# Will this change to a Trainium2 kernel pass its check?

The kernel runs 3 model parts in a row (unet, mamba780, pythia1b) on the 8 cores of one Trainium2 chip. It is written with Tile and Bass and kept as a source tree under src/, which a build step joins into one file. The check builds it, runs it in the instruction-level simulator with the race detector on, and compares the outputs with a reference. The source before the change passes.

## The change

~~~diff
--- a/src/common/groupnorm.py
+++ b/src/common/groupnorm.py
@@ -18,14 +18,35 @@
     v.wait_ge(dv, at + 5)
     v.tensor_tensor(lo[:, two], mv[:, two], hi[:, two], ALU.subtract).then_inc(dv, 1)
     k.pe.wait_ge(dv, at + 6)
-    bank = k.ps[6]
+    sums(k, a)
+def sums(k, a):
+    hi, lo, bank = k.sb["gn_hi"], k.sb["gn_lo"], k.ps[6]
     for b in range(2):
         block = k.sb["groups"][:, (2 * a + b) * 128 : (2 * a + b + 1) * 128]
         for term in (hi, lo):
-            mm = k.pe.matmul(bank[:, 2 * b : 2 * b + 2], block, term[:, two], start=(a + b == 0 and term is hi),
+            mm = k.pe.matmul(bank[:, 2 * b : 2 * b + 2], block, term[:, 2 * a : 2 * a + 2], start=(a + b == 0 and term is hi),
                              stop=(a == 1 and term is lo), skip_group_check=True)
     if a:
         mm.then_inc(k.sem("gn.pe"), 1)
+def moments_both(k, n, src0, src1):
+    v, dv, at = k.dve, k.sem("gn.dv"), DVE_STEPS * n
+    st, mv, hi, lo = (k.sb[x] for x in ("gn_st", "gn_mv", "gn_hi", "gn_lo"))
+    for a, src in enumerate((src0, src1)):
+        v.bn_stats(st[:, 6 * a : 6 * a + 6], src).then_inc(dv, 1)
+    for a in range(2):
+        v.wait_ge(dv, at + 1 + a)
+        v.bn_aggr(mv[:, 2 * a : 2 * a + 2], st[:, 6 * a : 6 * a + 6]).then_inc(dv, 1)
+    for a in range(2):
+        mean, var = mv[:, 2 * a : 2 * a + 1], mv[:, 2 * a + 1 : 2 * a + 2]
+        v.wait_ge(dv, at + 3 + a)
+        v.scalar_tensor_tensor(var, mean, mean, var, ALU.mult, ALU.add).then_inc(dv, 1)
+    v.wait_ge(dv, at + 6)
+    v.tensor_copy(hi[:], mv[:]).then_inc(dv, 1)
+    v.wait_ge(dv, at + 7)
+    v.tensor_tensor(lo[:], mv[:], hi[:], ALU.subtract).then_inc(dv, 5)
+    k.pe.wait_ge(dv, at + 12)
+    for a in range(2):
+        sums(k, a)
 def combine(k, n, gain, bias, shift):
     v, dv, at = k.dve, k.sem("gn.dv"), DVE_STEPS * n + 12
     gm, sc, bi, ms = (k.sb[x] for x in ("gn_gm", "gn_sc", "gn_bi", "gn_ms"))
--- a/src/unet/conv.py
+++ b/src/unet/conv.py
@@ -1,8 +1,9 @@
 from src.common.exchange import PIECES, arrival, gather160
-from src.common.groupnorm import DVE_STEPS, combine, moments
+from src.common.groupnorm import DVE_STEPS, combine, moments, moments_both
 from src.common.kernel import ACT, ALU, BF
 from src.common.stream import RING, TURN, ring
 from src.unet.config import B1, B2, BA, CHUNKS, COL, CUT, G1, G2, GA, S1, S2, ZERO
+from src.unet import load
 from src.unet.plan import L_C1, L_C2
 def convolve(k, c, w, first, g, wide, fold):
     pe, cv = k.pe, k.sem("un.cv")
@@ -42,11 +43,12 @@
 def block1(k):
     s, vec, v, a = k.sb, k.sb["vec"], k.dve, k.act
     wide, fold = k.ps[0][:].bitcast(BF)[:, 0:512], k.ps[1][:].bitcast(BF)[:, 0:128]
-    v.wait_ge(k.sem("in.dv"), 5)
-    moments(k, 0, 0, wide, vec[:, ZERO])
-    moments(k, 0, 1, fold, vec[:, ZERO])
+    v.wait_ge(k.sem("in.pe"), 1)
+    k.pe.wait_ge(k.sem("in.grp"), 1)
+    moments_both(k, 0, wide, fold)
+    load.first_vectors(k)
     combine(k, 0, vec[:, G1], vec[:, B1], vec[:, ZERO])
-    a.wait_ge(k.sem("gn.dv"), 7)
+    a.wait_ge(k.sem("gn.dv"), 2)
     a.copy(s["x0"][:], wide)
     a.copy(s["x1"][:], fold)
     activate(k, 0, wide, fold, ACT.Silu)
@@ -56,7 +58,7 @@
 def block2(k):
     vec, v, cv = k.sb["vec"], k.dve, k.sem("un.cv")
     wide, fold = k.ps[4][:], k.ps[5][:, 0:128]
-    v.wait_ge(k.sem("in.dv"), 10)
+    v.wait_ge(k.sem("in.dv"), 9)
     for a, src in enumerate((wide, fold)):
         v.wait_ge(cv, 1 + a)
         moments(k, 1, a, src, vec[:, S1])
--- a/src/unet/load.py
+++ b/src/unet/load.py
@@ -11,11 +11,15 @@
     k.pool.remote_dma_hostgen_rebase()
     k.sp.dma_start(out=s["xt"][:], in_=ins["unet_x"].rearrange("(i p) c -> p i c", p=128)).then_inc(ld, 16)
     k.sp.dma_start(out=s["groups_f"][:], in_=table[:, 128:640]).then_inc(k.sem("in.g"), 16)
-    for i, name in enumerate(VECTORS):
+    for i, name in enumerate(VECTORS[:2]):
+        k.act.dma_start(out=s["vrow"][i : i + 1, :], in_=ins[f"unet_{name}"].unsqueeze(0)).then_inc(k.sem("in.v1"), 16)
+    load_table(k, SILU)
+    k.act.wait_ge(k.sem("in.g"), 16)
+    k.act.copy(s["groups"][:], s["groups_f"][:]).then_inc(k.sem("in.grp"), 1)
+    for i, name in enumerate(VECTORS[2:], 2):
         row = ins[f"unet_{name}"]
         row = row if name == "time" else row.unsqueeze(0)
-        k.act.dma_start(out=s["vrow"][i : i + 1, :], in_=row).then_inc(k.sem("in.v1") if i < 2 else lv, 16)
-    load_table(k, SILU)
+        k.act.dma_start(out=s["vrow"][i : i + 1, :], in_=row).then_inc(lv, 16)
     odd = k.rank(k.act) % 2
     for i, x in enumerate("qk"):
         row = ins[f"unet_b_{x}"].unsqueeze(0)
@@ -41,29 +45,30 @@
         v.memset(s[g][:, :, COL + POS : COL + POS + 1], 0.0)
     v.wait_ge(ld, 32)
     v.tensor_copy(s["eye_bf"][:], s["eye"][:]).then_inc(dv, 1)
-    v.wait_ge(k.sem("in.v1"), 32)
-    four(k, 2).then_inc(dv, 1)
-    wide, fold, cols, eye = k.ps[0][:].bitcast(BF), k.ps[1][:].bitcast(BF), k.ps[2][:].bitcast(BF), s["eye_bf"]
+    wide, fold, eye = k.ps[0][:].bitcast(BF), k.ps[1][:].bitcast(BF), s["eye_bf"]
     pe.wait_ge(dv, 1)
     for i in range(4):
         pe.transpose(wide[:, 128 * i : 128 * i + 128], s["xt"][:, i, 0:128], eye[:])
     for i in range(4):
         mm = pe.transpose(fold[32 * i : 32 * i + 32, 0:128], s["xt"][:, i, 128:160], eye[:], tile_position=(0, 32 * i))
     mm.then_inc(tp, 1)
+def first_vectors(k):
+    s, v, pe, dv, tp = k.sb, k.dve, k.pe, k.sem("in.dv"), k.sem("in.pe")
+    cols, eye = k.ps[2][:].bitcast(BF), s["eye_bf"]
+    v.wait_ge(k.sem("in.v1"), 32)
+    four(k, 2).then_inc(dv, 1)
     pe.wait_ge(dv, 2)
     pe.transpose(cols[:, 0:2], s["vrow"][0:2, 0:128], eye[0:2, 0:2])
     pe.transpose(cols[:, 16:18], s["vrow4"][0:2], eye[0:2, 0:2]).then_inc(tp, 1)
     v.wait_ge(tp, 2)
     for tile in range(2):
         v.tensor_copy(s["vec"][:, 0:2, tile], cols[:, 16 * tile : 16 * tile + 2]).then_inc(dv, 1)
-    v.wait_ge(k.sem("in.g"), 16)
-    v.tensor_copy(s["groups"][:], s["groups_f"][:]).then_inc(dv, 1)
 def vectors(k):
     s, v, pe, dv, tp = k.sb, k.dve, k.pe, k.sem("in.dv"), k.sem("in.pe")
     cols, eye = k.ps[2][:].bitcast(BF), s["eye_bf"]
     v.wait_ge(k.sem("in.v"), 16 * (NV - 2 + 8))
     four(k, NV).then_inc(dv, 1)
-    pe.wait_ge(dv, 6)
+    pe.wait_ge(dv, 5)
     pe.transpose(cols[:, 0:NV], s["vrow"][0:NV, 0:128], eye[0:NV, 0:NV])
     pe.transpose(cols[:, 16 : 16 + NV], s["vrow4"][0:NV], eye[0:NV, 0:NV])
     pe.transpose(cols[:, 32:36], s["brow"][:], eye[0:4, 0:4])
@@ -73,7 +78,7 @@
         v.tensor_copy(s["vec"][:, 2:NV, tile], cols[:, 16 * tile + 2 : 16 * tile + NV]).then_inc(dv, 1)
     v.tensor_copy(s["bcol"][:], cols[:, 32:36])
     v.tensor_copy(s["bvb"][:], k.ps[3][:, 0:160]).then_inc(dv, 1)
-    v.wait_ge(dv, 9)
+    v.wait_ge(dv, 8)
     v.tensor_scalar(s["bcol"][:, 0:2], s["bcol"][:, 0:2], 0.125, None, ALU.mult)
     v.tensor_tensor(s["vec"][:, S1], s["vec"][:, S1], s["vec"][:, TIME], ALU.add).then_inc(dv, 1)
 
--- a/src/unet/qkv.py
+++ b/src/unet/qkv.py
@@ -50,7 +50,7 @@
             mm.then_inc(k.sem("un.v"), 1)
 def evacuate(k):
     s, a, v, qa, qd = k.sb, k.act, k.dve, k.sem("un.qa"), k.sem("un.qd")
-    a.wait_ge(k.sem("in.dv"), 10)
+    a.wait_ge(k.sem("in.dv"), 9)
     a.wait_ge(k.sem("un.q1"), 1)
     a.activation(s["q0"][:], k.ps[0][:], ACT.Identity, bias=s["bcol"][:, 0:1], scale=0.125).then_inc(qa, 1)
     a.wait_ge(k.sem("un.k2"), 1)
~~~

## Review

The diff replaces two calls of moments with moments_both, adds then_inc(dv, 5), and moves the wait of the scalar engine from 7 to 2. How do moments, combine and the step constant count gn.dv, and which tiles do they read and write in src/common/groupnorm.py?

~~~text
$ cat -n src/common/groupnorm.py | sed -n '1,60p'
1	from src.common.kernel import ALU
2	DVE_STEPS = 19
3	EPS, SIZE = 1e-6, 40
4	def moments(k, n, a, src, shift):
5	    v, dv, at = k.dve, k.sem("gn.dv"), DVE_STEPS * n + 6 * a
6	    st, mv, hi, lo = k.sb["gn_st"][:, 6 * a : 6 * a + 6], k.sb["gn_mv"], k.sb["gn_hi"], k.sb["gn_lo"]
7	    two = slice(2 * a, 2 * a + 2)
8	    mean, var = mv[:, 2 * a : 2 * a + 1], mv[:, 2 * a + 1 : 2 * a + 2]
9	    v.bn_stats(st, src).then_inc(dv, 1)
10	    v.wait_ge(dv, at + 1)
11	    v.bn_aggr(mv[:, two], st).then_inc(dv, 1)
12	    v.wait_ge(dv, at + 2)
13	    v.tensor_tensor(mean, mean, shift[:, a : a + 1], ALU.add).then_inc(dv, 1)
14	    v.wait_ge(dv, at + 3)
15	    v.scalar_tensor_tensor(var, mean, mean, var, ALU.mult, ALU.add).then_inc(dv, 1)
16	    v.wait_ge(dv, at + 4)
17	    v.tensor_copy(hi[:, two], mv[:, two]).then_inc(dv, 1)
18	    v.wait_ge(dv, at + 5)
19	    v.tensor_tensor(lo[:, two], mv[:, two], hi[:, two], ALU.subtract).then_inc(dv, 1)
20	    k.pe.wait_ge(dv, at + 6)
21	    bank = k.ps[6]
22	    for b in range(2):
23	        block = k.sb["groups"][:, (2 * a + b) * 128 : (2 * a + b + 1) * 128]
24	        for term in (hi, lo):
25	            mm = k.pe.matmul(bank[:, 2 * b : 2 * b + 2], block, term[:, two], start=(a + b == 0 and term is hi),
26	                             stop=(a == 1 and term is lo), skip_group_check=True)
27	    if a:
28	        mm.then_inc(k.sem("gn.pe"), 1)
29	def combine(k, n, gain, bias, shift):
30	    v, dv, at = k.dve, k.sem("gn.dv"), DVE_STEPS * n + 12
31	    gm, sc, bi, ms = (k.sb[x] for x in ("gn_gm", "gn_sc", "gn_bi", "gn_ms"))
32	    mean, e2 = gm[:, 0:4:2], gm[:, 1:4:2]
33	    v.wait_ge(k.sem("gn.pe"), n + 1)
34	    v.tensor_scalar(gm[:], k.ps[6][:, 0:4], 1.0 / SIZE, None, ALU.mult).then_inc(dv, 1)
35	    v.wait_ge(dv, at + 1)
36	    v.tensor_tensor(sc[:], mean, mean, ALU.mult).then_inc(dv, 1)
37	    v.wait_ge(dv, at + 2)
38	    v.scalar_tensor_tensor(sc[:], e2, EPS, sc[:], ALU.add, ALU.subtract).then_inc(dv, 1)
39	    k.pool.wait_ge(dv, at + 3)
40	    k.pool.tensor_tensor(sc[:], sc[:], k.sb["neghalf"][:, 0:2], ALU.pow).then_inc(k.sem("gn.pool"), 1)
41	    v.tensor_tensor(ms[:], shift, mean, ALU.subtract).then_inc(dv, 1)
42	    v.wait_ge(k.sem("gn.pool"), n + 1)
43	    v.tensor_tensor(sc[:], sc[:], gain, ALU.mult).then_inc(dv, 1)
44	    v.wait_ge(dv, at + 5)
45	    for a in range(2):
46	        v.scalar_tensor_tensor(bi[:, a : a + 1], ms[:, a : a + 1], sc[:, a : a + 1], bias[:, a : a + 1], ALU.mult, ALU.add).then_inc(dv, 1)
~~~

In the diff moments_both adds 2+2+2+1+5=12 to gn.dv, the base that combine at line 30 of the listing expects. Hazards opened: other waiters on renumbered in.dv; readers or memory of groups and groups_f; vec read in combine; registration of in.grp; the name load in the joined build. From the semaphores and tiles of the diff: which lines of src/ name them?

~~~text
$ grep -rnE 'in\.(dv|g|grp|pe|v1|v)"|gn\.(dv|pe)"|"groups|groups_f|"gn_|def sem|first_vectors|import load|load\.' src
src/schedule.py:12:    load.dmas(k)
src/schedule.py:15:    load.turn(k)
src/schedule.py:19:    load.vectors(k)
src/common/groupnorm.py:5:    v, dv, at = k.dve, k.sem("gn.dv"), DVE_STEPS * n + 6 * a
src/common/groupnorm.py:6:    st, mv, hi, lo = k.sb["gn_st"][:, 6 * a : 6 * a + 6], k.sb["gn_mv"], k.sb["gn_hi"], k.sb["gn_lo"]
src/common/groupnorm.py:23:        block = k.sb["groups"][:, (2 * a + b) * 128 : (2 * a + b + 1) * 128]
src/common/groupnorm.py:28:        mm.then_inc(k.sem("gn.pe"), 1)
src/common/groupnorm.py:30:    v, dv, at = k.dve, k.sem("gn.dv"), DVE_STEPS * n + 12
src/common/groupnorm.py:31:    gm, sc, bi, ms = (k.sb[x] for x in ("gn_gm", "gn_sc", "gn_bi", "gn_ms"))
src/common/groupnorm.py:33:    v.wait_ge(k.sem("gn.pe"), n + 1)
src/common/kernel.py:20:    def sem(self, name):
src/unet/plan.py:6:    ("groups", (P, 512), BF, "CONST", 512),
src/unet/plan.py:7:    ("groups_f", (P, 512), F32, "UA", 14944),
src/unet/plan.py:28:    ("gn_st", (P, 12), F32, "UA", 7072),
src/unet/plan.py:29:    ("gn_mv", (P, 4), F32, "UA", 7136),
src/unet/plan.py:30:    ("gn_gm", (P, 4), F32, "UA", 7168),
src/unet/plan.py:31:    ("gn_hi", (P, 4), BF, "CONST", 1536),
src/unet/plan.py:32:    ("gn_lo", (P, 4), BF, "CONST", 1568),
src/unet/plan.py:33:    ("gn_ms", (P, 2), F32, "CONST", 1600),
src/unet/plan.py:34:    ("gn_sc", (P, 2), F32, "UA", 7200),
src/unet/plan.py:35:    ("gn_bi", (P, 2), F32, "UA", 7232),
src/unet/conv.py:35:    a.wait_ge(k.sem("gn.dv"), DVE_STEPS * n + 18)
src/unet/conv.py:36:    a.activation(s["h0"][:], src0, func, bias=s["gn_bi"][:, 0:1], scale=s["gn_sc"][:, 0:1]).then_inc(h, 1)
src/unet/conv.py:37:    a.wait_ge(k.sem("gn.dv"), DVE_STEPS * n + 19)
src/unet/conv.py:38:    a.activation(s["h1"][:], src1, func, bias=s["gn_bi"][:, 1:2], scale=s["gn_sc"][:, 1:2]).then_inc(h, 1)
src/unet/conv.py:45:    v.wait_ge(k.sem("in.dv"), 5)
src/unet/conv.py:49:    a.wait_ge(k.sem("gn.dv"), 7)
src/unet/conv.py:59:    v.wait_ge(k.sem("in.dv"), 10)
src/unet/load.py:8:    s, ins, ld, lv = k.sb, k.ins, k.sem("in.x"), k.sem("in.v")
src/unet/load.py:13:    k.sp.dma_start(out=s["groups_f"][:], in_=table[:, 128:640]).then_inc(k.sem("in.g"), 16)
src/unet/load.py:17:        k.act.dma_start(out=s["vrow"][i : i + 1, :], in_=row).then_inc(k.sem("in.v1") if i < 2 else lv, 16)
src/unet/load.py:33:    ld, dv, tp = k.sem("in.x"), k.sem("in.dv"), k.sem("in.pe")
src/unet/load.py:44:    v.wait_ge(k.sem("in.v1"), 32)
src/unet/load.py:59:    v.wait_ge(k.sem("in.g"), 16)
src/unet/load.py:60:    v.tensor_copy(s["groups"][:], s["groups_f"][:]).then_inc(dv, 1)
src/unet/load.py:62:    s, v, pe, dv, tp = k.sb, k.dve, k.pe, k.sem("in.dv"), k.sem("in.pe")
src/unet/load.py:64:    v.wait_ge(k.sem("in.v"), 16 * (NV - 2 + 8))
src/unet/qkv.py:53:    a.wait_ge(k.sem("in.dv"), 10)
~~~

The list shows the in.dv waiters: load.py, conv.py:45 and 59, qkv.py:53; groups_f lies in UA at 14944 per src/unet/plan.py:7, gn_st at 7072. The listed load.py lines leave open the full queue order. In src/unet/load.py, what stands ahead on each engine, where is vec ZERO set, and what do turn and vectors wait for?

~~~text
$ cat -n src/unet/load.py | sed -n '1,80p'
1	from concourse import bass
2	from src.common.kernel import ALU, BF
3	from src.common.tables import SILU, load_table
4	from src.common.consts import first_table
5	from src.unet.config import COL, POS, S1, TIME, VECTORS, ZERO
6	NV = len(VECTORS)
7	def dmas(k):
8	    s, ins, ld, lv = k.sb, k.ins, k.sem("in.x"), k.sem("in.v")
9	    table = k.nc.inline_tensor(first_table(), name="first_table")
10	    k.act.dma_start(out=s["eye"][:], in_=table[:, 0:128]).then_inc(ld, 16)
11	    k.pool.remote_dma_hostgen_rebase()
12	    k.sp.dma_start(out=s["xt"][:], in_=ins["unet_x"].rearrange("(i p) c -> p i c", p=128)).then_inc(ld, 16)
13	    k.sp.dma_start(out=s["groups_f"][:], in_=table[:, 128:640]).then_inc(k.sem("in.g"), 16)
14	    for i, name in enumerate(VECTORS):
15	        row = ins[f"unet_{name}"]
16	        row = row if name == "time" else row.unsqueeze(0)
17	        k.act.dma_start(out=s["vrow"][i : i + 1, :], in_=row).then_inc(k.sem("in.v1") if i < 2 else lv, 16)
18	    load_table(k, SILU)
19	    odd = k.rank(k.act) % 2
20	    for i, x in enumerate("qk"):
21	        row = ins[f"unet_b_{x}"].unsqueeze(0)
22	        k.act.dma_start(out=s["brow"][2 * i : 2 * i + 1, :], in_=row[:, bass.ds(odd * 192, 128)]).then_inc(lv, 16)
23	        for half in (0, 64):
24	            k.act.dma_start(out=s["brow"][2 * i + 1 : 2 * i + 2, half : half + 64], in_=row[:, 128:192]).then_inc(lv, 16)
25	    row = ins["unet_b_v"].unsqueeze(0)
26	    k.act.dma_start(out=s["brv"][:, 0:128], in_=row[:, bass.ds(odd * 192, 128)]).then_inc(lv, 16)
27	    k.act.dma_start(out=s["brv"][:, 128:160], in_=row[:, bass.ds(odd * 32 + 128, 32)]).then_inc(lv, 16)
28	def four(k, n):
29	    src = k.sb["vrow"][0:n, 128:160].unsqueeze(1).to_broadcast([n, 4, 32])
30	    return k.dve.tensor_copy(k.sb["vrow4"][0:n].rearrange("p (j c) -> p j c", j=4), src)
31	def turn(k):
32	    s, v, pe = k.sb, k.dve, k.pe
33	    ld, dv, tp = k.sem("in.x"), k.sem("in.dv"), k.sem("in.pe")
34	    v.memset(s["ones_bf"][:], 1.0)
35	    v.memset(s["inv64"][:], 1.0 / 64)
36	    v.memset(s["neghalf"][:], -0.5)
37	    v.memset(s["warm"][:], 0.0)
38	    v.memset(s["vec"][:, ZERO, :], 0.0)
39	    for g in ("gA", "gB"):
40	        v.memset(s[g][:, :, COL - 1 : COL], 0.0)
41	        v.memset(s[g][:, :, COL + POS : COL + POS + 1], 0.0)
42	    v.wait_ge(ld, 32)
43	    v.tensor_copy(s["eye_bf"][:], s["eye"][:]).then_inc(dv, 1)
44	    v.wait_ge(k.sem("in.v1"), 32)
45	    four(k, 2).then_inc(dv, 1)
46	    wide, fold, cols, eye = k.ps[0][:].bitcast(BF), k.ps[1][:].bitcast(BF), k.ps[2][:].bitcast(BF), s["eye_bf"]
47	    pe.wait_ge(dv, 1)
48	    for i in range(4):
49	        pe.transpose(wide[:, 128 * i : 128 * i + 128], s["xt"][:, i, 0:128], eye[:])
50	    for i in range(4):
51	        mm = pe.transpose(fold[32 * i : 32 * i + 32, 0:128], s["xt"][:, i, 128:160], eye[:], tile_position=(0, 32 * i))
52	    mm.then_inc(tp, 1)
53	    pe.wait_ge(dv, 2)
54	    pe.transpose(cols[:, 0:2], s["vrow"][0:2, 0:128], eye[0:2, 0:2])
55	    pe.transpose(cols[:, 16:18], s["vrow4"][0:2], eye[0:2, 0:2]).then_inc(tp, 1)
56	    v.wait_ge(tp, 2)
57	    for tile in range(2):
58	        v.tensor_copy(s["vec"][:, 0:2, tile], cols[:, 16 * tile : 16 * tile + 2]).then_inc(dv, 1)
59	    v.wait_ge(k.sem("in.g"), 16)
60	    v.tensor_copy(s["groups"][:], s["groups_f"][:]).then_inc(dv, 1)
61	def vectors(k):
62	    s, v, pe, dv, tp = k.sb, k.dve, k.pe, k.sem("in.dv"), k.sem("in.pe")
63	    cols, eye = k.ps[2][:].bitcast(BF), s["eye_bf"]
64	    v.wait_ge(k.sem("in.v"), 16 * (NV - 2 + 8))
65	    four(k, NV).then_inc(dv, 1)
66	    pe.wait_ge(dv, 6)
67	    pe.transpose(cols[:, 0:NV], s["vrow"][0:NV, 0:128], eye[0:NV, 0:NV])
68	    pe.transpose(cols[:, 16 : 16 + NV], s["vrow4"][0:NV], eye[0:NV, 0:NV])
69	    pe.transpose(cols[:, 32:36], s["brow"][:], eye[0:4, 0:4])
70	    pe.matmul(k.ps[3][:, 0:160], s["ones_bf"][0:1, :], s["brv"][:]).then_inc(tp, 1)
71	    v.wait_ge(tp, 3)
72	    for tile in range(2):
73	        v.tensor_copy(s["vec"][:, 2:NV, tile], cols[:, 16 * tile + 2 : 16 * tile + NV]).then_inc(dv, 1)
74	    v.tensor_copy(s["bcol"][:], cols[:, 32:36])
75	    v.tensor_copy(s["bvb"][:], k.ps[3][:, 0:160]).then_inc(dv, 1)
76	    v.wait_ge(dv, 9)
77	    v.tensor_scalar(s["bcol"][:, 0:2], s["bcol"][:, 0:2], 0.125, None, ALU.mult)
78	    v.tensor_tensor(s["vec"][:, S1], s["vec"][:, S1], s["vec"][:, TIME], ALU.add).then_inc(dv, 1)
~~~

The list shows groups at CONST 512 and groups_f at UA 14944, both 512 columns wide, in src/unet/plan.py:6-7, without showing who else lies at those bytes. In src/unet/plan.py, which other tiles lie on the bytes of groups_f, groups, vrow, vec and the gn tiles?

~~~text
$ cat -n src/unet/plan.py | sed -n '1,70p'
1	from concourse import bass
2	from src.common.kernel import BF, F32, P
3	from src.unet.config import CHUNKS, MINE, PITCH
4	PLAN = [
5	    ("eye", (P, 128), F32, "CONST", 0),
6	    ("groups", (P, 512), BF, "CONST", 512),
7	    ("groups_f", (P, 512), F32, "UA", 14944),
8	    ("eye_bf", (P, 128), BF, "CONST", 2560),
9	    ("ones_bf", (P, 128), BF, "CONST", 2816),
10	    ("wc1", (P, CHUNKS, 3, MINE), BF, "UW", 0),
11	    ("wc2", (P, CHUNKS, 3, MINE), BF, "UW", 9600),
12	    ("wq", (P, CHUNKS, 192), BF, "UW", 19200),
13	    ("wk", (P, CHUNKS, 192), BF, "UW", 23040),
14	    ("wv", (P, CHUNKS, MINE), BF, "UW", 26880),
15	    ("wo", (P, CHUNKS, MINE), BF, "UW", 30080),
16	    ("gA", (P, CHUNKS, PITCH), BF, "UG", 0),
17	    ("gB", (P, CHUNKS, PITCH), BF, "UG", 11520),
18	    ("xt", (P, 4, MINE), BF, "UA", 0),
19	    ("x0", (P, 512), BF, "UA", 1280),
20	    ("x1", (P, 128), BF, "UA", 2304),
21	    ("xn0", (P, 512), F32, "UA", 2560),
22	    ("xn1", (P, 128), F32, "UA", 4608),
23	    ("h0", (P, 512), BF, "UA", 5120),
24	    ("h1", (P, 128), BF, "UA", 6144),
25	    ("vrow", (16, MINE), BF, "UA", 6400),
26	    ("vrow4", (16, 128), BF, "UA", 6720),
27	    ("vec", (P, 11, 2), F32, "UA", 6976),
28	    ("gn_st", (P, 12), F32, "UA", 7072),
29	    ("gn_mv", (P, 4), F32, "UA", 7136),
30	    ("gn_gm", (P, 4), F32, "UA", 7168),
31	    ("gn_hi", (P, 4), BF, "CONST", 1536),
32	    ("gn_lo", (P, 4), BF, "CONST", 1568),
33	    ("gn_ms", (P, 2), F32, "CONST", 1600),
34	    ("gn_sc", (P, 2), F32, "UA", 7200),
35	    ("gn_bi", (P, 2), F32, "UA", 7232),
36	    ("brow", (4, 128), BF, "UA", 7264),
37	    ("brv", (1, MINE), BF, "UA", 7520),
38	    ("bcol", (P, 4), F32, "UA", 7840),
39	    ("bvb", (P, MINE), F32, "UA", 7872),
40	    ("q0", (P, 512), BF, "UA", 8512),
41	    ("k0", (P, 512), BF, "UA", 9536),
42	    ("qs", (P, 256), BF, "UA", 10560),
43	    ("ks", (P, 512), BF, "UA", 11072),
44	    ("v0", (P, 4, MINE), BF, "UA", 12096),
45	    ("negm", (P, 3, 4), BF, "UA", 13376),
46	    ("mrow", (P, 512), BF, "UA", 13408),
47	    ("mrowc", (P, 256), BF, "UA", 14432),
48	    ("rec0", (P, 512), F32, "UA", 14944),
49	    ("rec1", (P, 128), F32, "UA", 16992),
50	    ("inv64", (P, 128), BF, "CONST", 3072),
51	    ("warm", (P, 512), BF, "MA", 26496),
52	    ("neghalf", (P, 128), F32, "CONST", 3456),
53	    ("pt", (P, 2, 4, 512), BF, "UG", 0),
54	    ("ptc", (P, 4, 512), BF, "MA", 12288),
55	    ("yT", (P, CHUNKS, 384), BF, "YT", 0),
56	]
57	L_C1, L_C2, EARLY, L_Q, L_QS, L_K, L_KS, L_V, L_VS, L_O = 0, 3, 6, 7, 8, 9, 10, 11, 12, 13
58	LOADS = 14
59	def _rows(dst, src):
60	    by = src.rearrange("(r q) n -> r q n", q=160)
61	    return [(dst[:, 0:8], src.rearrange("(r q) n -> q r n", q=160)[0:128])] + [(dst[:, 8 + h], by[:, 128 + h : 160 : 2]) for h in range(2)]
62	def loads(k):
63	    s, w = k.sb, {x: k.ins[f"unet_w_{x}"] for x in ("c1", "c2", "q", "k", "v", "o")}
64	    odd = k.rank(k.sp) % 2
65	    out = [_rows(s[f"w{c}"][:, :, j], w[c][j]) for c in ("c1", "c2") for j in range(3)]
66	    for x in "qk":
67	        out.append(_rows(s[f"w{x}"][:, :, 0:128], w[x][:, bass.ds(odd * 192, 128)]))
68	        out.append(_rows(s[f"w{x}"][:, :, 128:192], w[x][:, 128:192]))
69	    out.append(_rows(s["wv"][:, :, 0:128], w["v"][:, bass.ds(odd * 192, 128)]))
70	    out.append(_rows(s["wv"][:, :, 128:160], w["v"][:, bass.ds(odd * 32 + 128, 32)]))
~~~

The list shows src/schedule.py calling load.dmas at line 12, load.turn at 15 and load.vectors at 19, so the name load is already used there. In src/schedule.py, in which order are the pieces issued around block1, and what precedes it on the engines?

~~~text
$ cat -n src/schedule.py | sed -n '1,50p'
1	from src.common import arena, stream
2	from src.common.exchange import PIECES, arrival, on_rank0_wait, sends_done
3	from src.common.kernel import BF
4	from src.common.warm import warm
5	from src.common.tables import EXP, GELU, SILU, load_table
6	from src.mamba import conv as m_conv, decay, gate, norm, output as m_output, plan as mamba, prep, proj, rows, ssd
7	from src.pythia import attention as p_attention, ffn, norm as p_norm, output as p_output, plan as pythia, prep as p_prep, qkv as p_qkv
8	from src.unet import attention, conv, load, output, plan as unet
9	def after_gather(k, n):
10	    k.sp.wait_ge(arrival(k, n, "B"), 16 * (n // 2 + 1))
11	def unet_layer(k):
12	    load.dmas(k)
13	    weights = unet.loads(k)
14	    stream.issue(k, 0, weights[0 : unet.L_C2 + 1])
15	    load.turn(k)
16	    prep.columns_begin(k)
17	    prep.masks(k)
18	    conv.block1(k)
19	    load.vectors(k)
20	    k.act.wait_ge(arrival(k, 0, "B"), 16)
21	    prep.dmas(k)
22	    warm(k, 12, k.ps[7])
23	    conv.convolve1(k)
24	    after_gather(k, 0)
25	    stream.issue(k, unet.L_C2 + 1, weights[unet.L_C2 + 1 : 6])
26	    stream.issue(k, pythia.L_KP, pythia.early(k))
27	    stream.issue(k, unet.L_Q, weights[6:9])
28	    conv.block2(k)
29	    after_gather(k, 1)
30	    stream.issue(k, unet.L_KS, weights[9:])
31	    warm(k, 12, k.ps[0])
32	    conv.convolve2(k)
33	    conv.block3(k)
34	    p_prep.dmas(k)
35	    after_gather(k, 2)
36	    stream.issue(k, mamba.L_Z, mamba.loads(k))
37	    stream.issue(k, mamba.L_O, mamba.output_loads(k))
38	    prep.columns(k, k.ps[7])
39	    prep.diagonals(k)
40	    warm(k, 14, k.ps[5])
41	    attention.run(k)
42	    conv.send(k, 3, "gB", 256)
43	    prep.gains(k)
44	    prep.repeats(k)
45	    k.pe.wait_ge(k.sem("un.h"), 8)
46	    p_prep.columns(k, k.ps[5])
47	    p_prep.keys(k, (k.ps[0], k.ps[1]))
48	    output.project(k)
49	    warm(k, 16, k.ps[7])
50	def mamba_layer(k, y0):
~~~

src/schedule.py:15-19 puts prep.columns_begin and prep.masks between turn and block1; src/unet/plan.py:48 puts rec0 on groups_f; src/unet/load.py:38 zeroes ZERO. Hazards added: first_vectors now comes after that prep, and bank 2 or UA could be used there. From schedule lines 16-17, what do these functions in src/mamba/prep.py write, read and await?

~~~text
$ cat -n src/mamba/prep.py | sed -n '1,75p'
1	from src.common.consts import pick_table, second_table
2	from src.common.kernel import ALU, BF
3	from src.common.stream import RING, TURN, ring
4	from src.mamba.config import DT_END, FOLD, MASK
5	from src.mamba.plan import L_BC, L_BCX, L_DT, L_DTX, L_U, L_UX, L_Z, L_ZX, vectors
6	NVEC = 13
7	def columns_begin(k):
8	    k.dve.memset(k.sb["prow"][:], 0.0)
9	    k.dve.memset(k.sb["mvrow"][:], 0.0).then_inc(k.sem("mp.dv"), 1)
10	def dmas(k):
11	    ld = k.sem("mp.ld")
12	    table = k.nc.inline_tensor(second_table(), name="second_table")
13	    pick = k.nc.inline_tensor(pick_table(), name="pick_table")
14	    k.act.wait_ge(k.sem("mp.dv"), 1)
15	    for dst, src, slow in vectors(k):
16	        k.act.dma_start(out=dst, in_=src, allow_slow_non_contiguous=slow).then_inc(ld, 16)
17	    k.act.dma_start(out=k.sb["tri"][:], in_=table[:, :]).then_inc(ld, 16)
18	    k.act.dma_start(out=k.sb["pickx"][:], in_=pick[:, :]).then_inc(ld, 16)
19	def masks(k):
20	    k.pool.memset(k.sb["ones_f"][:], 1.0)
21	    m = k.sb["mask_f"][:].rearrange("p (i t) -> p i t", i=4)
22	    k.pool.memset(m, 0.0).then_inc(k.sem("mp.pool"), 1)
23	    k.pool.wait_ge(k.sem("mp.pool"), 1)
24	    k.pool.affine_select(m, m, pattern=[[0, 4], [1, 128]], compare_op=ALU.is_ge, fill=MASK, base=0, channel_multiplier=-1).then_inc(k.sem("mp.pool"), 1)
25	def columns(k, bank):
26	    s, pe, v, tp, dv = k.sb, k.pe, k.dve, k.sem("mp.pe"), k.sem("mp.dv")
27	    eye, b = s["eye_bf"], bank[:].bitcast(BF)
28	    pe.wait_ge(k.sem("mp.ld"), 16 * (NVEC + 2))
29	    pe.transpose(b[:, 0:17], s["mvrow"][:], eye[0:17, 0:17])
30	    for m in range(5):
31	        pe.transpose(b[:, 32 + 4 * m : 36 + 4 * m], s["trow"][:, 128 * m : 128 * m + 128], eye[0:4, 0:4])
32	    pe.matmul(bank[:, 64:82], s["ones_bf"][0:1, :], s["brow3"][:]).then_inc(tp, 1)
33	    v.memset(s["wcol"][:], 1.0)
34	    v.wait_ge(tp, 1)
35	    v.wait_ge(k.sem("mp.pool"), 2)
36	    v.tensor_copy(s["mask4"][:], s["mask_f"][:]).then_inc(dv, 1)
37	    v.tensor_copy(s["gcol"][:], b[:, 0:17]).then_inc(dv, 1)
38	    v.tensor_copy(s["tapc"][:], b[:, 32:52]).then_inc(dv, 1)
39	    v.tensor_copy(s["b18"][:], bank[:, 64:82]).then_inc(dv, 1)
40	    v.wait_ge(dv, 5)
41	    v.tensor_copy(s["skc"][0:64, :], s["b18"][0:64, 12:18:2])
42	    v.tensor_copy(s["skc"][64:128, :], s["b18"][64:128, 13:18:2]).then_inc(dv, 1)
43	    v.wait_ge(dv, 6)
44	    v.memset(s["wcol"][:, 0:1], 2.0)
45	    v.memset(s["wcol"][0:96, 1:2], 2.0)
46	    v.memset(s["wcol"][0:16, 8:10], 2.0)
47	    v.tensor_copy(s["tri_bf"][:], s["tri"][:])
48	    v.tensor_copy(s["pick"][:], s["pickx"][:]).then_inc(dv, 1)
49	def diagonals(k):
50	    s, v = k.sb, k.dve
51	    v.wait_ge(k.sem("mp.dv"), 7)
52	    for i in range(20):
53	        v.tensor_scalar(s["dg"][:, i], s["eye_bf"][:], s["tapc"][:, i : i + 1], None, ALU.mult)
54	    for m in range(3):
55	        mm = v.tensor_scalar(s["dskip"][:, m], s["eye_bf"][:], s["skc"][:, m : m + 1], None, ALU.mult)
56	    mm.then_inc(k.sem("mp.dv"), 1)
57	def gains(k):
58	    s, v = k.sb, k.dve
59	    for i in (L_Z, L_ZX, L_U, L_UX, L_BC, L_BCX, L_DT, L_DTX):
60	        v.wait_ge(ring(k, i), TURN * (i // RING + 1))
61	    for ch in range(10):
62	        w = s["win"][:, ch, 0:DT_END]
63	        v.tensor_scalar(w, w, s["gcol"][:, ch : ch + 1], None, ALU.mult).then_inc(k.sem("mp.w"), 1)
64	def repeats(k):
65	    s, v = k.sb, k.dve
66	    v.wait_ge(k.sem("mp.w"), 10)
67	    for ch, x, rows in FOLD:
68	        w = s["win"][0:rows, ch, 0:DT_END]
69	        v.scalar_tensor_tensor(w, s["win"][0:rows, x, 0:DT_END], s["gcol"][0:rows, x : x + 1], w, ALU.mult, ALU.add).then_inc(k.sem("mp.w"), 1)
~~~

src/unet/load.py:18 has load_table after the old row DMAs on the scalar engine, and conv.py:49 lists the moved wait. From the diff's block1 hunk, what do activate, block1 and block2 in src/unet/conv.py read and wait for, and does anything there overwrite banks 0, 1, 2 or 6?

~~~text
$ cat -n src/unet/conv.py | sed -n '1,75p'
1	from src.common.exchange import PIECES, arrival, gather160
2	from src.common.groupnorm import DVE_STEPS, combine, moments
3	from src.common.kernel import ACT, ALU, BF
4	from src.common.stream import RING, TURN, ring
5	from src.unet.config import B1, B2, BA, CHUNKS, COL, CUT, G1, G2, GA, S1, S2, ZERO
6	from src.unet.plan import L_C1, L_C2
7	def convolve(k, c, w, first, g, wide, fold):
8	    pe, cv = k.pe, k.sem("un.cv")
9	    def taps(chunks, a, b, begin, end):
10	        for j in range(3):
11	            i = first + j
12	            pe.wait_ge(ring(k, i), TURN * (i // RING + 1))
13	            for ch in chunks:
14	                at = COL - 1 + j
15	                mm = pe.matmul(wide[:, a:b], w[:, ch, j, 0:128], g[:, ch, at + a : at + b], start=(begin and j + ch == 0),
16	                               stop=(end and j == 2 and ch == 7), skip_group_check=True)
17	        return mm
18	    pe.wait_ge(arrival(k, c, "A"), 16)
19	    taps(range(8), 0, 256, True, False)
20	    pe.wait_ge(arrival(k, c, "F"), 32)
21	    taps((8, 9), 0, 512, False, False)
22	    pe.wait_ge(arrival(k, c, "B"), 16)
23	    taps(range(8), 256, 512, False, True).then_inc(cv, 1)
24	    for j in range(3):
25	        for ch in range(CHUNKS):
26	            for q in range(4):
27	                at = COL - 1 + j + 128 * q
28	                mm = pe.matmul(fold[32 * q : 32 * q + 32, 0:128], w[:, ch, j, 128:160], g[:, ch, at : at + 128],
29	                               start=(j + ch == 0), stop=(j * CHUNKS + ch == 29), tile_position=(0, 32 * q))
30	    mm.then_inc(cv, 1)
31	def activate(k, n, src0, src1, func):
32	    s, a, h = k.sb, k.act, k.sem("un.h")
33	    if n:
34	        a.wait_ge(k.sem("agl"), PIECES * n)
35	    a.wait_ge(k.sem("gn.dv"), DVE_STEPS * n + 18)
36	    a.activation(s["h0"][:], src0, func, bias=s["gn_bi"][:, 0:1], scale=s["gn_sc"][:, 0:1]).then_inc(h, 1)
37	    a.wait_ge(k.sem("gn.dv"), DVE_STEPS * n + 19)
38	    a.activation(s["h1"][:], src1, func, bias=s["gn_bi"][:, 1:2], scale=s["gn_sc"][:, 1:2]).then_inc(h, 1)
39	def send(k, n, buf, cut):
40	    k.pool.wait_ge(k.sem("un.h"), 2 * n + 2)
41	    gather160(k, n, k.sb[buf], COL, k.sb["h0"][:], k.sb["h1"], cut)
42	def block1(k):
43	    s, vec, v, a = k.sb, k.sb["vec"], k.dve, k.act
44	    wide, fold = k.ps[0][:].bitcast(BF)[:, 0:512], k.ps[1][:].bitcast(BF)[:, 0:128]
45	    v.wait_ge(k.sem("in.dv"), 5)
46	    moments(k, 0, 0, wide, vec[:, ZERO])
47	    moments(k, 0, 1, fold, vec[:, ZERO])
48	    combine(k, 0, vec[:, G1], vec[:, B1], vec[:, ZERO])
49	    a.wait_ge(k.sem("gn.dv"), 7)
50	    a.copy(s["x0"][:], wide)
51	    a.copy(s["x1"][:], fold)
52	    activate(k, 0, wide, fold, ACT.Silu)
53	    send(k, 0, "gA", CUT)
54	def convolve1(k):
55	    convolve(k, 0, k.sb["wc1"], L_C1, k.sb["gA"], k.ps[4], k.ps[5])
56	def block2(k):
57	    vec, v, cv = k.sb["vec"], k.dve, k.sem("un.cv")
58	    wide, fold = k.ps[4][:], k.ps[5][:, 0:128]
59	    v.wait_ge(k.sem("in.dv"), 10)
60	    for a, src in enumerate((wide, fold)):
61	        v.wait_ge(cv, 1 + a)
62	        moments(k, 1, a, src, vec[:, S1])
63	    combine(k, 1, vec[:, G2], vec[:, B2], vec[:, S1])
64	    activate(k, 1, wide, fold, ACT.Silu)
65	    send(k, 1, "gB", CUT)
66	def convolve2(k):
67	    convolve(k, 1, k.sb["wc2"], L_C2, k.sb["gB"], k.ps[2], k.ps[3])
68	def block3(k):
69	    s, vec, v, cv, dv = k.sb, k.sb["vec"], k.dve, k.sem("un.cv"), k.sem("un.res")
70	    v.wait_ge(k.sem("un.h"), 2)
71	    for a, (out, bank, x) in enumerate((("xn0", k.ps[2][:], "x0"), ("xn1", k.ps[3][:, 0:128], "x1"))):
72	        v.wait_ge(cv, 3 + a)
73	        v.scalar_tensor_tensor(s[out][:], bank, vec[:, S2, a : a + 1], s[x][:], ALU.add, ALU.add).then_inc(dv, 1)
74	        v.wait_ge(dv, 1 + a)
75	        moments(k, 2, a, s[out][:], vec[:, ZERO])
~~~

The grep placed sem at src/common/kernel.py:20, without its body. The diff adds the name in.grp and uses the attribute sem. In src/common/kernel.py, does sem create any new name, and is there a limit or a list?

~~~text
$ cat -n src/common/kernel.py | sed -n '1,60p'
1	from concourse import mybir
2	BF, F32 = mybir.dt.bfloat16, mybir.dt.float32
3	ACT = mybir.ActivationFunctionType
4	ALU = mybir.AluOpType
5	AXIS = mybir.AxisListType
6	P = 128
7	CORES = 8
8	class Placed(dict):
9	    touched = frozenset()
10	    def __getitem__(self, name):
11	        self.touched = self.touched | {name}
12	        return super().__getitem__(name)
13	class Kernel:
14	    def __init__(self, tc, ins, outs):
15	        nc = tc.nc
16	        self.tc, self.nc = tc, nc
17	        self.ins, self.outs = {n: x[:] for n, x in ins.items()}, [x[:] for x in outs]
18	        self.pe, self.act, self.dve, self.pool, self.sp = nc.tensor, nc.scalar, nc.vector, nc.gpsimd, nc.sync
19	        self.sb, self.ps, self.sems, self._rank = Placed(), Placed(), {}, {}
20	    def sem(self, name):
21	        if name not in self.sems:
22	            self.sems[name] = self.tc.alloc_semaphore(name.replace(".", "_"))
23	        return self.sems[name]
24	    def rank(self, eng):
25	        if id(eng) not in self._rank:
26	            self._rank[id(eng)] = eng.partition_id()
27	        return self._rank[id(eng)]
~~~

src/common/kernel.py:20-23 allocates any new name, and the prep and conv lines write neither bank 2 nor 6 before block1's sums. src/mamba/prep.py:8-9 has the vector engine clear prow and mvrow right after turn, which in the diff no longer awaits in.pe or in.g. Where do prow, mvrow, mask_f, ones_f lie?

~~~text
$ grep -rnE '"(prow|mvrow|mask_f|ones_f|UA|UG|UW|MA|CONST|YT)"|VECTORS *=|ZERO\b.*=|\bG1\b.*=' src
src/mamba/output.py:64:    pe.matmul(bank_s[:, 0:LAST], s["ones_f"][0:LAST, :], s["dgs"][:]).then_inc(k.sem("mo.pe24"), 1)
src/mamba/decay.py:32:    pe.matmul(bank[:, 18:36], s["ones_f"][:], s["da"][:]).then_inc(k.sem("md.pe"), 1)
src/mamba/plan.py:7:PLAN = pack("CONST", 4096, [("tri", (P, 128), F32), ("ones_f", (P, 128), F32), ("mask4", (P, 512), BF), ("mask_f", (P, 512), F32)])
src/mamba/plan.py:9:PLAN += pack("CONST", 1632, [("tri_bf", (P, 128), BF), ("dah", (P, 18), BF), ("dal", (P, 18), BF), ("gT24", (P, 3, 32), BF)])
src/mamba/plan.py:11:PLAN += pack("UG", 0, [("rx", (ROWS, 3, CH), BF), ("r24", (96, 2, CH), BF), ("link", (P, 384), BF), ("put2", (P, 2, 128), BF), ("pb", (P, 2, CH), BF),
src/mamba/plan.py:13:PLAN += pack("UG", 9216, [("yb", (P, 3, 512), BF)])
src/mamba/plan.py:14:PLAN += pack("UG", 15360, [("p24", (96, 512), BF)])
src/mamba/plan.py:15:PLAN += pack("MA", 7680, [("rb", (P, 3, CH), BF)])
src/mamba/plan.py:16:PLAN += pack("UA", 6400, [
src/mamba/plan.py:19:PLAN += pack("UA", 19456, [("wcol", (P, 10), BF), ("pick", (P, 80), BF)])
src/mamba/plan.py:20:PLAN += pack("UA", 2560, [("xrow", (LAST, CH), BF), ("xres", (P, 12, LAST), BF)])
src/mamba/plan.py:21:PLAN += pack("MA", 0, [("sq", (P, CHUNKS, 384), BF)])
src/mamba/plan.py:22:PLAN += pack("MA", 0, [("sz", (P, 3, MINE), BF), ("mg", (P, 3, MINE), BF), ("gT", (P, 3, 384), BF), ("sqj", (P, MINE), BF)])
src/mamba/plan.py:23:PLAN += pack("MA", 7680, [("Rb", (P, 384), F32), ("uS", (P, 5, 392), BF), ("valT", (P, 3, 384), BF), ("putT", (P, 384), BF), ("getT", (P, 384), BF)])
src/mamba/plan.py:24:PLAN += pack("MA", 16992, [
src/mamba/plan.py:25:    ("dg", (P, 20, 128), BF), ("dskip", (P, 3, 128), BF), ("mvrow", (17, 128), BF), ("trow", (4, 640), BF), ("brow3", (1, 18), BF),
src/mamba/plan.py:30:PLAN += pack("UG", 12288, [("pb2", (P, CH), BF)])
src/mamba/plan.py:52:    g, r = ins["g_a"], s["mvrow"]
src/mamba/prep.py:8:    k.dve.memset(k.sb["prow"][:], 0.0)
src/mamba/prep.py:9:    k.dve.memset(k.sb["mvrow"][:], 0.0).then_inc(k.sem("mp.dv"), 1)
src/mamba/prep.py:20:    k.pool.memset(k.sb["ones_f"][:], 1.0)
src/mamba/prep.py:21:    m = k.sb["mask_f"][:].rearrange("p (i t) -> p i t", i=4)
src/mamba/prep.py:29:    pe.transpose(b[:, 0:17], s["mvrow"][:], eye[0:17, 0:17])
src/mamba/prep.py:36:    v.tensor_copy(s["mask4"][:], s["mask_f"][:]).then_inc(dv, 1)
src/pythia/plan.py:8:PLAN += pack("MA", 0, [("kp", (P, TOK, HEAD), BF)])
src/pythia/plan.py:9:PLAN += pack("UW", 0, [("wup", (P, CHUNKS, 128 * UP), BF)])
src/pythia/plan.py:11:PLAN += pack("SPARE", 3712, [("prow", (NROWS, 128), BF), ("pcol", (P, NROWS), F32), ("rot", (64, 64), BF)])
src/pythia/plan.py:12:PLAN += pack("UA", 1280, [("y2row", (TOK, 2048), BF)])
src/pythia/plan.py:13:PLAN += pack("UA", 6400, [
src/pythia/plan.py:19:PLAN += pack("MA", 0, [("rv", (P, 8, 2 * TOK), F32), ("po", (P, CHUNKS, TOK), F32), ("ysl", (P, 2, TOK), F32),
src/pythia/attention.py:19:        pe.matmul(bank[0:TOK, PAST : PAST + 1], s["prod"][:, m], s["ones_f"][:, 0:1], start=(m == 0), stop=(m == 1))
src/pythia/attention.py:41:    pe.matmul(bank_d[:, 0 : 2 * TOK], s["ones_f"][0:TOK, :], s["dg2"][:].rearrange("p i t -> p (i t)")).then_inc(ap, 1)
src/pythia/prep.py:10:        k.act.dma_start(out=s["prow"][at : at + n, :], in_=ins[f"pythia1b_{name}"].rearrange("(k p) -> k p", p=128)).then_inc(ld, 16)
src/pythia/prep.py:14:            k.act.dma_start(out=s["prow"][row : row + 1, half : half + ROT], in_=ins[f"pythia1b_{name}"]).then_inc(ld, 16)
src/pythia/prep.py:19:    pe.transpose(b[:, 0:NROWS], s["prow"][:], s["eye_bf"][0:NROWS, 0:NROWS]).then_inc(k.sem("pp.pe"), 1)
src/unet/config.py:7:VECTORS = ("g_r1", "b_r1", "b_c1c", "time", "g_r2", "b_r2", "b_c2c", "g_at", "b_at", "b_o")
src/unet/config.py:8:G1, B1, S1, TIME, G2, B2, S2, GA, BA, BO, ZERO = range(11)
src/unet/plan.py:5:    ("eye", (P, 128), F32, "CONST", 0),
src/unet/plan.py:6:    ("groups", (P, 512), BF, "CONST", 512),
src/unet/plan.py:7:    ("groups_f", (P, 512), F32, "UA", 14944),
(88 lines in all)
~~~

src/mamba/plan.py:24-25 places mvrow in MA and src/pythia/plan.py:11 prow in SPARE, neither in the UA arena of groups_f; the arena bases were not shown. src/unet/config.py:7-8 keeps time at index 3. The diff adds sums and the attribute call load.first_vectors: how does src/build.py join modules, and can names clash?

~~~text
$ cat -n src/build.py | sed -n '1,70p'
1	"""Joins the modules under src/ into the graded kernel file: python src/build.py [output file].
2	
3	The modules import each other as usual, by full path: "from src.common.arena import place", "from src.common import arena".
4	The walk starts at src/main.py. In the joined file each module's top-level names get the module's path as a prefix, so two
5	modules may use the same name. Not supported: "import *", imports of src modules inside a function, look-ups of a
6	module's names by string (globals(), getattr on a module), assignments to another module's names.
7	"""
8	import ast
9	import json
10	import sys
11	from pathlib import Path
12	
13	SRC = Path(__file__).resolve().parent
14	NAME = (SRC / "NAME").read_text().strip()
15	FUNCS = (ast.FunctionDef, ast.AsyncFunctionDef, ast.Lambda)
16	COMPS = (ast.ListComp, ast.SetComp, ast.DictComp, ast.GeneratorExp)
17	
18	
19	def path_of(module):
20	    return SRC.parent / (module.replace(".", "/") + ".py")
21	
22	
23	def bound(nodes):
24	    """Names that these statements bind in their own scope."""
25	    out, todo = set(), list(nodes)
26	    while todo:
27	        n = todo.pop()
28	        if isinstance(n, (ast.FunctionDef, ast.AsyncFunctionDef, ast.ClassDef)):
29	            out.add(n.name)
30	        elif isinstance(n, (ast.Import, ast.ImportFrom)):
31	            out |= {(a.asname or a.name).split(".")[0] for a in n.names}
32	        elif isinstance(n, COMPS):
33	            todo += [x for x in ast.walk(n) if isinstance(x, ast.NamedExpr)]
34	        elif not isinstance(n, ast.Lambda):
35	            if isinstance(n, ast.Name) and not isinstance(n.ctx, ast.Load):
36	                out.add(n.id)
37	            if isinstance(n, (ast.ExceptHandler, ast.MatchAs, ast.MatchStar)) and n.name:
38	                out.add(n.name)
39	            todo += ast.iter_child_nodes(n)
40	    return out
41	
42	
43	class Module:
44	    def __init__(self, name):
45	        self.name, self.text = name, path_of(name).read_text()
46	        self.tree = ast.parse(self.text, str(path_of(name)))
47	        self.prefix = "" if name == "src.main" else name.removeprefix("src.").replace(".", "_") + "__"
48	        self.names, self.modules, self.drop, self.edits, self.strong, self.futures = {}, {}, [], [], set(), []
49	        for n in ast.walk(self.tree):
50	            ours = isinstance(n, ast.ImportFrom) and (n.level or (n.module or "").split(".")[0] == "src")
51	            ours = ours or isinstance(n, ast.Import) and any(a.name.split(".")[0] == "src" for a in n.names)
52	            if ours and (n not in self.tree.body or getattr(n, "level", 0)):
53	                sys.exit(f"{path_of(name)}:{n.lineno}: import src modules at the top of the file, by full path")
54	            if ours:
55	                self.drop.append(n)
56	                for a in n.names:
57	                    if isinstance(n, ast.Import):
58	                        if not a.asname:
59	                            sys.exit(f"{path_of(name)}:{n.lineno}: write 'import {a.name} as x'")
60	                        self.modules[a.asname] = a.name
61	                    elif path_of(f"{n.module}.{a.name}").exists():
62	                        self.modules[a.asname or a.name] = f"{n.module}.{a.name}"
63	                    else:
64	                        self.names[a.asname or a.name] = (n.module, a.name, n.lineno)
65	            elif isinstance(n, ast.ImportFrom) and n.module == "__future__":
66	                self.drop.append(n)
67	        self.own = bound(n for n in self.tree.body if n not in self.drop)
68	        self.imports = list(dict.fromkeys([m for m, _, _ in self.names.values()] + list(self.modules.values())))
69	
70	    def resolve(self, name, at):
~~~

The diff increments gn.dv by 5 from one vector instruction, uses load_table from src/common/tables.py earlier on the scalar queue, and relies on separate arenas. What does load_table do, does any engine instruction already increment by more than 1, and where are the arena bases set?

~~~text
$ grep -rnE 'then_inc\([^)]*\)?, ?([2-9]|1[0-57-9])\)|InstLoad|load_act|\.activation\(.*(warm|junk|tab)|SPARE|BASE|ARENA|REGIONS|def (load_table|sums|place|arena)|eng\.|ACT_TABLE|act_func' src/common
src/common/arena.py:3:BASE, END = 16512, 229344
src/common/arena.py:4:SIZES = dict(CONST=8192, UW=33280, UG=23040, UA=19968, MO=9216, PK=49152, MA=27648, MW=29568, YT=7680, SPARE=4960)
src/common/arena.py:5:START, _at = {}, BASE
src/common/arena.py:20:def place(k, plan):
src/common/arena.py:34:            eng.nop().then_inc(fin, 1)
src/common/tables.py:2:def load_table(k, name):
src/common/tables.py:3:    k.act.preload_act_table_set(name)
src/common/kernel.py:26:            self._rank[id(eng)] = eng.partition_id()
~~~

The vec copies carry in.dv 3 and 4, and combine reads gain and bias on the same engine after later gn.dv waits, so in-order completion decides. From then_inc in the diff: what do the libraries and stubs say on its value, and on ordering inside one engine for the race detector?

~~~text
$ grep -rnE 'def then_inc|then_inc.*(value|amount|max|limit|only)|sem.?inc.*(value|max|limit|must)|assert .*inc|race.?detect|in.order' lib/concourse
(library or docs, not printed)
~~~

src/build.py:3-5 and 61-62 allow module imports, prefixing names; src/common/arena.py:4 lists UA, MA and SPARE separately; tables.py:3 only preloads. No printed line settles the increment of 5 on an engine instruction or the detector's order inside one engine: the library lines did not show it, so both stay open and are weighed. The arena placing code was not read. Does the changed kernel pass?

## Verdict

1. Change: the two moments interleave, groups is copied by the scalar engine, first_vectors runs after the sums, and in.dv loses one step.
2. gn.dv: 2+2+2+1+5=12 meets groupnorm.py:30. The wait for 2 covers both bn_stats, as 7 did at conv.py:49. The removed shift is the zero of load.py:38.
3. in.dv: the steps are now 1 eye_bf, 2 four, 3-4 vec, 5 four, 6-7 vec, 8 bvb, 9 S1. The waits at load.py:66 and 76, conv.py:59 and qkv.py:53 are lowered to match; conv.py:45 becomes in.pe 1.
4. groups: in.dv 5 guarded it; now in.grp holds the tensor engine. plan.py:6 and 31 keep it at 512 to 1536, below gn_hi. prow and mvrow (prep.py:8-9) lie in SPARE and MA, not UA.
5. Deadlock: sums need in.grp, which needs in.g from load.py:13. first_vectors' transposes follow the sums; the vector engine issues its twelve counts before it waits for in.pe 2. No cycle appears.
6. Weightiest: combine reads vec without waiting for in.dv 4. Lines 35, 37 and 44 wait for later vector instructions. load.py:74-77 covers the unsignalled bcol copy through a later count, so this is likely ordered.
7. Open: a then_inc of 5 on an engine was not verified; likely accepted.

Forecast: passes.

## The check

~~~text
tile_stack_unet_mamba780_pythia1b.py: 36 modules, 1780 lines
Relative error of output 0 in the simulator: 2.764e-03
Relative error of output 1 in the simulator: 4.705e-03
Relative error of output 2 in the simulator: 5.471e-03
1 passed
~~~

## What the pass rests on

The check printed 1 passed, so the increment of 5 was accepted and no race was reported. The guard of groups now rests on in.grp, whose copy runs on the scalar engine instead of the vector engine. In the changed src/, which lines raise or await in.grp and in.g, and which touch groups?

~~~text
$ grep -rnE 'in\.grp|in\.g"|"groups' src
src/common/groupnorm.py:25:        block = k.sb["groups"][:, (2 * a + b) * 128 : (2 * a + b + 1) * 128]
src/unet/plan.py:6:    ("groups", (P, 512), BF, "CONST", 512),
src/unet/plan.py:7:    ("groups_f", (P, 512), F32, "UA", 14944),
src/unet/conv.py:47:    k.pe.wait_ge(k.sem("in.grp"), 1)
src/unet/load.py:13:    k.sp.dma_start(out=s["groups_f"][:], in_=table[:, 128:640]).then_inc(k.sem("in.g"), 16)
src/unet/load.py:17:    k.act.wait_ge(k.sem("in.g"), 16)
src/unet/load.py:18:    k.act.copy(s["groups"][:], s["groups_f"][:]).then_inc(k.sem("in.grp"), 1)
~~~

The grep over src/ shows one wait for in.grp, at src/unet/conv.py:47, one increment, at src/unet/load.py:18, and one reader of groups, at src/common/groupnorm.py:25. How does the check end when that single wait is removed and everything else stays?

The wait for in.grp at src/unet/conv.py:47 holds the tensor engine until the scalar engine has copied groups_f into groups at src/unet/load.py:18. Before the change the vector engine made that copy, so the gn.dv waits also ordered it. Now the vector engine's statistics do not depend on the scalar engine's copy into groups, so gn.dv 12 does not order the copy. Without the wait, the matmuls of sums, whose block is taken from groups at src/common/groupnorm.py:25, read groups with no order after the write: a data race, or a read of unwritten bytes if they come first.

~~~diff
--- a/src/unet/conv.py
+++ b/src/unet/conv.py
@@ -44,7 +44,6 @@
     s, vec, v, a = k.sb, k.sb["vec"], k.dve, k.act
     wide, fold = k.ps[0][:].bitcast(BF)[:, 0:512], k.ps[1][:].bitcast(BF)[:, 0:128]
     v.wait_ge(k.sem("in.pe"), 1)
-    k.pe.wait_ge(k.sem("in.grp"), 1)
     moments_both(k, 0, wide, fold)
     load.first_vectors(k)
     combine(k, 0, vec[:, G1], vec[:, B1], vec[:, ZERO])
~~~

The run should fail with a data race (RaceCondition) on groups between the scalar engine's copy and the tensor engine's matmul; an uninitialized read of groups is the less likely form.

~~~text
tile_stack_unet_mamba780_pythia1b.py: 36 modules, 1779 lines
E   concourse.bass_interp.WorkerRaceCondition: Worker process crashed during simulation: 1 (exit code 1), 2 (exit code 1), 3 (exit code 1), 4 (exit code 1), 5 (exit code 1), 6 (exit code 1), 7 (exit code 1), 8 (exit code 1)
E   Worker 1 raised bass_rust.RaceCondition: Single-core race (core 0)
E   READ(timed_kernel/groups_95) without proper synchronization with prior op WRITE(timed_kernel/groups_95) which is Activation instruction #4, but this READ is only synchronized with Activation instructions through #0.
E   Prior Instruction I-262 : ACT TensorCopy wait:S[in_g]>=16 out=[dt.bfloat16@timed_kernel/groups_95_set:[[512, 128], [1, 512]]] in=[dt.float32@timed_kernel/groups_f_96_set:[[512, 128], [1, 512]]]  update:S[in_grp]++1 layer=timed_kernel
E   Current Instruction I-339 :  PE Matmult wait:S[gn_dv]>=12 out=[dt.float32@bank6_set:[[512, 128], [1, 2]]] in=[dt.bfloat16@timed_kernel/gn_hi_120_set:[[4, 128], [1, 2]], dt.bfloat16@timed_kernel/groups_95_set:[[512, 128], [1, 128]]] start_tensor_calc=True stop_tensor_calc=False tile_size=(128, 128) tile_position=(0, 0)  layer=timed_kernel
E   Prior WRITE AP: PhysicalAccessPattern(ap=[[512, 128], [1, 512]], offset=0, dtype=dt.bfloat16, dynamic_ap_info=None, memref='timed_kernel/groups_95', memsetref='timed_kernel/groups_95_set', shape_register=None, bass_ap=None)
E   Current READ AP: PhysicalAccessPattern(ap=[[512, 128], [1, 128]], offset=0, dtype=dt.bfloat16, dynamic_ap_info=None, memref='timed_kernel/groups_95', memsetref='timed_kernel/groups_95_set', shape_register=None, bass_ap=None)
E   Shadow view of prior WRITE:40
E   Shadow view of current READ:62
E   Prior Instruction Traceback:
E     File "test_sim_stack_unet_mamba780_pythia1b.py", line 1161, in test_tile_stack_unet_mamba780_pythia1b
E       _rtest()
E     File "test_sim_stack_unet_mamba780_pythia1b.py", line 867, in test_tile_stack_unet_mamba780_pythia1b
E       _ret = tile_stack_unet_mamba780_pythia1b_kernel(tc, ins, outs)
E     File "src/main.py:9, in tile_stack_unet_mamba780_pythia1b_kernel
E       schedule__run(common_kernel__Kernel(tc, ins, outs))
E     File "src/schedule.py:181, in schedule__run
E       schedule__unet_layer(k)
E     File "src/schedule.py:12, in schedule__unet_layer
E       unet_load__dmas(k)
E     File "src/unet/load.py:18, in unet_load__dmas
E       k.act.copy(s["groups"][:], s["groups_f"][:]).then_inc(k.sem("in.grp"), 1)
E   Current Instruction Traceback:
E     File "test_sim_stack_unet_mamba780_pythia1b.py", line 1161, in test_tile_stack_unet_mamba780_pythia1b
E       _rtest()
E     File "test_sim_stack_unet_mamba780_pythia1b.py", line 867, in test_tile_stack_unet_mamba780_pythia1b
E       _ret = tile_stack_unet_mamba780_pythia1b_kernel(tc, ins, outs)
E     File "src/main.py:9, in tile_stack_unet_mamba780_pythia1b_kernel
E       schedule__run(common_kernel__Kernel(tc, ins, outs))
E     File "src/schedule.py:181, in schedule__run
E       schedule__unet_layer(k)
E     File "src/schedule.py:18, in schedule__unet_layer
E       unet_conv__block1(k)
E     File "src/unet/conv.py:47, in unet_conv__block1
E       common_groupnorm__moments_both(k, 0, wide, fold)
E     File "src/common/groupnorm.py:49, in common_groupnorm__moments_both
E       common_groupnorm__sums(k, a)
E     File "src/common/groupnorm.py:27, in common_groupnorm__sums
E       mm = k.pe.matmul(bank[:, 2 * b : 2 * b + 2], block, term[:, 2 * a : 2 * a + 2], start=(a + b == 0 and term is hi),
E   caused by RuntimeError: in instruction I-339: OpDebugInfo(OpDebugInfoData { op_name: None, tensorizer_id: None, filename: Some("tile_stack_unet_mamba780_pythia1b.py"), lineno: Some(1326), bass_funcname: Some("common_groupnorm__sums"), kernel_name: Some("test_tile_stack_unet_mamba780_pythia1b:timed_kernel"), 
E   (The other workers' errors are in this exception's `raised`, and on stderr.)
1 failed
~~~

## Why

The change moves the copy from groups_f into groups from the vector engine to the scalar engine (src/unet/load.py:18), where it raises in.grp. In block1 the tensor engine waits for in.grp at src/unet/conv.py:47 before the matmuls of sums read groups. With that wait the changed kernel passed. With it alone removed, worker 1 raised RaceCondition on groups: the matmul waited for gn.dv 12, the copy was Activation instruction #4, and the read was synchronized with Activation instructions only through #0. The runs do not isolate the renumbered in.dv counts, the increment of 5 or the later place of first_vectors. In these runs the read of groups held where the waits before the matmul covered the copy, and failed where the remaining gn.dv wait left it out.

Read before the verdict: src/common/groupnorm.py:1-60, src/unet/load.py:1-80, src/unet/plan.py:1-70, src/schedule.py:1-50, src/mamba/prep.py:1-75, src/unet/conv.py:1-75, src/common/kernel.py:1-60, src/build.py:1-70.
